# Will this change to a Trainium2 kernel pass its check?

The kernel runs 3 model parts in a row (bertl, olmo1, exaone) on the 8 cores of one Trainium2 chip. It is written with Tile and Bass and kept as a source tree under src/, which a build step joins into one file. The check builds it, runs it in the instruction-level simulator with the race detector on, and compares the outputs with a reference. The source before the change passes.

## The change

~~~diff
--- a/src/bertl/chain.py
+++ b/src/bertl/chain.py
@@ -21,12 +21,12 @@
         *(step(f"sc{h}", at(attn.scores, h), "q k", "sc") for h in heads),
         *(step(f"T{h}", at(attn.flip, h), f"sc{h}", "T") for h in heads),
         step("V0", at(attn.mix, 0), "T0 v", "V"),
-        step("V1", at(attn.mix, 1), "T1 V0", "V", wire=6.5),
+        step("V1", at(attn.mix, 1), "T1 <V0", "V", wire=6.5),
         step("o", norm.project, "V1 own"),
         step("ln1m", norm.ln1_mean, "o"),
         step("ln1v", norm.ln1_var, "ln1m", wire=7.5),
-        *(step(f"up{m}", at(mlp.up, m), f"up{m - 1}" if m else "ln1v", "up") for m in range(FT)),
-        *(step(f"down{m}", at(mlp.down, m), f"down{m - 1}" if m else f"up{FT - 1}", "down", 8.0 * (m == KT - 1)) for m in range(KT)),
+        *(step(f"up{m}", at(mlp.up, m), "ln1v" + f" <up{m - 1}" * (m > 0), "up") for m in range(FT)),
+        *(step(f"down{m}", at(mlp.down, m), f"up{FT - 1}" + f" <down{m - 1}" * (m > 0), "down", 8.0 * (m == KT - 1)) for m in range(KT)),
         step("fold", norm.fold, f"down{KT - 1}"),
         step("ln2m", norm.ln2_mean, "fold"),
         step("ln2v", norm.ln2_var, "ln2m"),
--- a/src/common/order.py
+++ b/src/common/order.py
@@ -12,7 +12,7 @@
     wire: float = 0.0
 def maker(layer, stream, costs):
     def step(name, run, needs="", kind=None, wire=0.0):
-        full = lambda n: n if "." in n else f"{layer}.{n}.{stream}"
+        full = lambda n: n if "." in n else f"<{layer}.{n[1:]}.{stream}" if n[0] == "<" else f"{layer}.{n}.{stream}"
         row = costs[kind or name]
         row = row if not isinstance(row, dict) else row[stream]
         return Step(full(name), lambda k: run(k, stream), tuple(full(n) for n in needs.split()), *row, wire)
@@ -23,7 +23,7 @@
     assert sorted(known) == sorted(plain), set(known) ^ set(plain)
     at = {n: i for i, n in enumerate(names)}
     for s in steps:
-        assert all(at[n] < at[s.name] for n in s.needs), s
+        assert all(at[n.lstrip("<")] < at[s.name] for n in s.needs), s
     return [known[n] if n[0] != "+" else Step(f"warm{i}", lambda k, n=int(n): warm(k, n)) for i, n in enumerate(names)]
 def after(tc, inst, other, sync=True):
     kind = mybir.DependencyClass.Sync if sync else mybir.DependencyClass.NoSync
--- a/src/olmo1/chain.py
+++ b/src/olmo1/chain.py
@@ -26,17 +26,18 @@
     steps += [step("v", qkv.v, "flat")]
     steps += [step("o", oproj.oproj, "V0 V1", wire=6.0), step("fold", norm.fold, "o"), step("lnm", norm.ln_mean, "fold")]
     steps += [step("lnv", norm.ln_var, "lnm", wire=6.0 if a else 8.0)]
-    last = "lnv"
+    last = ""
     if not a:
-        steps += [step("gu", mlp.first, last)]
-        last = "gu"
+        steps += [step("gu", mlp.first, "lnv")]
+        last = " <gu"
     for m in range(0 if a else 2, FT):
         for n in "gu":
-            steps += [step(f"{n}{m}", lambda k, s, n=n, m=m: mlp.half(k, s, n, m), last, "half")]
-            last = f"{n}{m}"
+            steps += [step(f"{n}{m}", lambda k, s, n=n, m=m: mlp.half(k, s, n, m), "lnv" + last, "half")]
+            last = f" <{n}{m}"
+    last = ""
     for m in range(KT):
-        steps += [step(f"down{m}", at(mlp.down, m), last, "down", (5.5 if a else 4.5) * (m % PIECE[s] == PIECE[s] - 1))]
-        last = f"down{m}"
+        steps += [step(f"down{m}", at(mlp.down, m), f"u{FT - 1}" + last, "down", (5.5 if a else 4.5) * (m % PIECE[s] == PIECE[s] - 1))]
+        last = f" <down{m}"
     for i in range(KT // PIECE[s]):
         steps += [step(f"out{i}", at(out.out, i), f"down{(i + 1) * PIECE[s] - 1}", "out", 7.0 if a else 0.0)]
         steps += [step(f"tok{i}", at(out.tokens, i), f"out{i}" + (" e.sc" if a else ""), "tok", 30.0 if a else 5.5)]
--- a/src/order.py
+++ b/src/order.py
@@ -1,17 +1,17 @@
 ORDER = """
-+10 b.flip.A b.flip.B b.own.A b.own.B b.vectors b.q.A b.k.A b.k.B b.sc0.A b.v.A b.sc1.A b.T0.A b.q.B b.T1.A b.V0.A
-b.sc0.B b.V1.A b.v.B b.sc1.B b.T0.B b.V0.B b.T1.B b.V1.B +6 b.o.A b.ln1m.A +3 b.ln1v.A b.o.B +2 b.ln1m.B +3 b.ln1v.B
-+14 b.up0.A b.up1.A b.up2.A b.up3.A b.up0.B b.down0.A b.up1.B b.down1.A b.up2.B b.down2.A b.up3.B b.down3.A b.down0.B
-b.down4.A b.down1.B b.down5.A b.down2.B b.down6.A b.down3.B o.tables b.down7.A b.down4.B b.down5.B b.down6.B b.down7.B
-e.flip0 e.flip1 e.flip2 e.flip3 b.fold.A +3 b.ln2m.A +3 b.ln2v.A +3 b.fold.B +3 o.hnm.A +3 b.ln2m.B +3 o.hnv.A +3
-e.flip4 e.flip5 e.flip6 e.flip7 b.ln2v.B +6 o.hnm.B +3 o.hnv.B +3 o.flat.A +3 o.k1.A o.q1.A o.q0.A o.k0.A o.sc1.A
-o.v.A o.sc0.A o.T1.A o.V1.A o.T0.A o.V0.A o.flat.B o.o.A +3 o.q1.B o.k1.B o.q0.B o.fold.A +3 o.lnm.A +2 o.sc1.B
-o.lnv.A o.k0.B o.v.B o.T1.B o.sc0.B o.V1.B o.g0.A o.u0.A o.T0.B o.g1.A o.V0.B o.u1.A o.g2.A o.o.B o.u2.A o.g3.A o.u3.A
-o.g4.A o.u4.A o.fold.B o.g5.A o.u5.A o.lnm.B o.g6.A o.u6.A o.lnv.B o.g7.A o.u7.A o.down0.A o.down1.A o.down2.A
-o.down3.A o.down4.A o.down5.A o.down6.A o.down7.A o.down8.A o.down9.A o.down10.A o.down11.A o.down12.A o.down13.A
-o.down14.A o.down15.A o.gu.B o.out0.A o.g2.B o.u2.B o.g3.B o.u3.B e.qkv o.g4.B o.u4.B e.qT b.out.A o.g5.B e.sc b.out.B
-o.tok0.A o.u5.B o.g6.B e.pT o.u6.B e.mix o.g7.B o.u7.B o.down0.B o.down1.B o.down2.B o.down3.B e.o o.down4.B o.down5.B
-o.down6.B o.down7.B o.down8.B o.down9.B o.down10.B e.norm o.out0.B o.tok0.B o.down11.B o.down12.B e.gu o.out1.B
-o.tok1.B o.down13.B e.down o.down14.B o.down15.B o.out2.B o.tok2.B e.fold e.norm2 o.out3.B o.tok3.B e.out
++10 b.flip.B b.flip.A b.own.A b.own.B b.vectors b.q.A b.k.A b.sc0.A b.k.B b.sc1.A b.v.A b.T0.A b.q.B b.T1.A b.V0.A
+b.V1.A b.sc0.B b.sc1.B b.v.B b.T0.B +1 b.T1.B b.V0.B b.o.A b.V1.B b.ln1m.A +2 b.ln1v.A +9 b.o.B b.ln1m.B +1 b.up0.A
+b.ln1v.B b.up1.A b.up2.A b.up3.A b.down0.A b.down1.A b.down2.A b.down3.A b.down4.A b.down5.A b.up0.B b.up1.B b.up2.B
+b.up3.B b.down6.A b.down7.A b.down0.B b.down1.B b.down2.B b.down3.B o.tables +14 b.down4.B b.down5.B b.down6.B
+b.down7.B e.flip0 e.flip1 e.flip2 e.flip3 b.fold.A +2 b.ln2m.A +2 b.ln2v.A b.fold.B o.hnm.A b.ln2m.B o.hnv.A b.ln2v.B
++5 o.hnm.B +2 o.hnv.B e.flip4 e.flip5 e.flip6 e.flip7 o.flat.A +1 o.k1.A o.k0.A o.q0.A o.q1.A o.v.A o.sc0.A o.sc1.A +2
+o.T0.A o.T1.A o.V0.A o.V1.A o.flat.B o.o.A o.k0.B o.q0.B o.q1.B o.k1.B o.sc0.B o.fold.A o.sc1.B o.v.B o.lnm.A o.T0.B
+o.T1.B o.lnv.A o.V0.B o.V1.B o.o.B o.g0.A o.u0.A o.g1.A o.u1.A o.g2.A o.u2.A o.g3.A o.u3.A o.g4.A o.fold.B o.u4.A
+o.g5.A o.lnm.B o.u5.A o.g6.A o.u6.A o.lnv.B o.g7.A o.u7.A o.down0.A o.down1.A o.down2.A o.down3.A o.down4.A o.down5.A
+o.down6.A o.down7.A o.down8.A o.down9.A o.down10.A o.down11.A o.down12.A o.down13.A o.down14.A o.down15.A o.gu.B
+o.out0.A o.g2.B o.u2.B o.g3.B e.qkv o.u3.B o.g4.B e.qT o.u4.B b.out.B b.out.A e.sc o.g5.B o.u5.B e.pT o.g6.B e.mix
+o.tok0.A o.u6.B o.g7.B o.u7.B e.o o.down0.B o.down1.B o.down2.B o.down3.B o.down4.B o.down5.B e.norm o.down6.B
+o.out0.B o.down7.B o.tok0.B e.gu o.down8.B e.down o.down9.B o.down10.B o.down11.B o.down12.B o.down13.B o.down14.B
+o.down15.B o.out2.B o.out1.B o.tok2.B e.fold o.tok1.B e.norm2 o.out3.B o.tok3.B e.out
 """.split()
 
~~~

## Review

The diff rewrites the ORDER list in src/order.py and adds a "<" prefix to needs in both chain.py files. Which lines of src/ read ORDER, the needs field of a Step, or strip the "<" prefix?

~~~text
$ grep -rnE 'ORDER|\.needs|lstrip|order\.|import.*order|warm\(|def after|after\(' src
src/schedule.py:7:from src.order import ORDER
src/schedule.py:45:    order = arrange(parts(), ORDER, warm.rounds)
src/common/stream.py:1:from src.common import order
src/common/stream.py:14:            order.after(k.tc, section, self.gate)
src/common/order.py:26:        assert all(at[n] < at[s.name] for n in s.needs), s
src/common/order.py:27:    return [known[n] if n[0] != "+" else Step(f"warm{i}", lambda k, n=int(n): warm(k, n)) for i, n in enumerate(names)]
src/common/order.py:28:def after(tc, inst, other, sync=True):
src/order.py:1:ORDER = """
src/build.py:187:        order.append(name)
~~~

The grep showed ORDER read at src/schedule.py:45 and needs read at src/common/order.py:26, inside an assertion, so the "<" edges appear to act in that assertion. How does src/schedule.py use the arranged order, and what does it do before and after each step?

~~~text
$ cat -n src/schedule.py | sed -n '1,75p'
1	from src.bertl import chain as b, inp as b_inp, load as b_load, plan as b_plan
2	from src.common import consts, vectors, warm
3	from src.common.order import Step, arrange
4	from src.common.types import ENG
5	from src.exaone import chain as e, load as e_load, plan as e_plan
6	from src.exaone.config import VECTORS as E_VECTORS
7	from src.order import ORDER
8	from src.olmo1 import chain as o, fold as o_fold, load as o_load, out as o_out, plan as o_plan
9	from src.olmo1.config import KIN, VECTORS as O_VECTORS
10	EVENTS = {
11	    "b.q.A": (3, "o.fetch", "e.kraw"),
12	    "b.o.B": (0, "e.tables"),
13	    "b.up1.A": (5,),
14	    "b.fold.B": (2,),
15	    "o.q1.B": (2,),
16	    "o.fold.A": (2,),
17	    "o.g0.A": (2,),
18	    "o.fold.B": (0, "e.wqkv"),
19	    "o.g2.B": (0, "e.v"),
20	    "o.g3.B": (0, "e.wo"),
21	    "o.g4.B": (0, "e.wg"),
22	    "o.g5.B": (0, "e.wd"),
23	    "o.g6.B": (0, "e.wu"),
24	}
25	DRIP = "b.up0.A"
26	BERTL_WIRE = [f"{n}.{s}" for n in ("b.recvm", "b.hT", "b.recvd", "o.hn") for s in "AB"], {}, 8
27	OLMO1_WIRE = (
28	    ["o.recv.A", "o.recv.B", "o.h2.A", "o.h2.B", "e.mixA", "e.yA"],
29	    dict(y0_A=(8, 48, 1024), y0_B=(8, 48, 1024)) | o_out.drams(),
30	    24,
31	)
32	def begin(k, order):
33	    names = [f"bertl_{n}" for n in b_load.VECTORS] + [f"olmo1_{n}" for n in O_VECTORS] + [f"exaone_{n}" for n in E_VECTORS]
34	    k.at_olmo1 = k.folded = 0
35	    b_load.first(k, [s.name[-1] for s in order if s.name.startswith("b.flip")])
36	    consts.build(k)
37	    vectors.load(k, names)
38	    b_load.second(k)
39	    b_inp.own(k)
40	    k.wire.open(*BERTL_WIRE)
41	def parts():
42	    first = [Step("b.vectors", vectors.flip, ("b.flip.A", "b.flip.B"), 0.3, 0.3, 0.0, 0.5)]
43	    return [*first, *o.tables(), *(s for x in "AB" for s in b.chain(x) + o.chain(x)), *e.chain(), *e.flips()]
44	def steps():
45	    order = arrange(parts(), ORDER, warm.rounds)
46	    return [Step("start", lambda k: begin(k, order))] + order + [Step("end", lambda k: None)]
47	def drips(order):
48	    names = [s.name for s in order]
49	    return names[names.index(DRIP) :][: 3 * KIN]
50	def starts(order):
51	    out, left = {}, o_load.chunks()
52	    for s in order:
53	        n, *names = EVENTS.get(s.name, (0,))
54	        out |= dict.fromkeys([c[0] for c in left[:n]] + names, s.name)
55	        left = left[n:]
56	        if s.name in ("o.hnv.A", "o.hnv.B"):
57	            out["wire"] = s.name
58	    assert not left
59	    d = drips(order)
60	    return out | {"o.foldq": d[0], **{f"o.folded_{x}": d[i * KIN + KIN - 1] for i, x in enumerate("qkv")}, "o.foldedv": d[-1]}
61	def bufs(order):
62	    start = starts(order)
63	    return consts.bufs("start", "end") + vectors.bufs("start", "end") + b_plan.bufs() + o_plan.bufs(start) + e_plan.bufs(start)
64	def event(k, name):
65	    if name == "o.fetch":
66	        o_load.fetch_tables(k)
67	    elif name == "e.tables":
68	        e_load.tables(k)
69	    else:
70	        e_load.loads(k)[name[2:]]()
71	def run(k, order):
72	    drip, start = drips(order), starts(order)
73	    with k.tc.manual_schedule(engines={ENG.PE, ENG.Activation, ENG.DVE}):
74	        for s in order:
75	            k.first = None
~~~

Lines 35, 47 to 60 and 61 to 63 showed that the order decides the first loads by flip, the drips counted from b.up0.A, and the start steps passed to o_plan and e_plan. What does run at line 71 do for each step, and where are the bufs placed?

~~~text
$ cat -n src/schedule.py | sed -n '71,120p'
71	def run(k, order):
72	    drip, start = drips(order), starts(order)
73	    with k.tc.manual_schedule(engines={ENG.PE, ENG.Activation, ENG.DVE}):
74	        for s in order:
75	            k.first = None
76	            s.run(k)
77	            if s.name == start["wire"]:
78	                k.wire.close()
79	                k.wire.open(*OLMO1_WIRE)
80	            if s.name in drip:
81	                o_fold.drip(k)
82	            n, *names = EVENTS.get(s.name, (0,))
83	            k.stream.gate = k.first or k.stream.gate
84	            o_load.load(k, n)
85	            for x in names:
86	                event(k, x)
87	        k.wire.close()
~~~

Line 61 of src/schedule.py builds bufs from plan files with step names as start and end. Which lines of src/ construct a Buf or place it by order, and which lines give a step name as the start or the end?

~~~text
$ grep -rnE 'Buf\(|schedule\.bufs|bufs\(|def place|arena' src
src/olmo1/plan.py:1:from src.common.arena import Buf, both
src/olmo1/plan.py:16:        out.append(Buf(buf, (rows[name], cut.stop - cut.start), BF, start[buf], end))
src/olmo1/plan.py:18:def bufs(start):
src/olmo1/plan.py:20:        Buf("o.wc", (KIN, 3, 2 * P), BF, start["o.foldq"], QKV),
src/olmo1/plan.py:21:        Buf("o.ft", (2, 2 * P), F32, start["o.foldq"], start["o.foldedv"]),
src/olmo1/plan.py:22:        Buf("o.rtok", (4, 2, P), BF, start["o.fetch"], "o.tables"),
src/olmo1/plan.py:23:        Buf("o.cos", (4 * P,), BF, "o.tables", QKV),
src/olmo1/plan.py:24:        Buf("o.sin", (4 * P,), BF, "o.tables", QKV),
src/olmo1/plan.py:25:        Buf("o.k", (2, 4 * P), BF, QKV, (*both("o.sc0"), *both("o.sc1"))),
src/olmo1/plan.py:26:        Buf("o.v", (4, 2 * P), BF, both("o.v"), (*both("o.V0"), *both("o.V1"))),
src/olmo1/plan.py:33:            out.append(Buf(f"o.{name}.{s}", free, dtype, full(first), full(last), rows))
src/olmo1/plan.py:36:        out.append(Buf(f"o.hn.{s}", (CORES, KIN * own), BF, "start", f"o.flat.{s}"))
src/olmo1/plan.py:48:        out.append(Buf(f"o.recv.{s}", (CORES, KT * own), BF, start["wire"], "e.fold" if s == "A" else LAST))
src/olmo1/plan.py:52:        out.append(Buf(f"o.sums.{s}", (3, own), F32, f"b.ln2v.{s}", f"o.lnv.{s}"))
src/olmo1/plan.py:54:        out.append(Buf(f"o.h2.{s}", (CORES, KT * own), BF, start["wire"], "e.norm" if s == "A" else "o.u7.B"))
src/olmo1/plan.py:62:            out.append(Buf(f"o.ytok{i}.{s}", (PIECE[s] * P,), BF, f"o.tok{i}.{s}", (f"o.tok{i}.{s}", "e.o") if s == "A" else "end", own))
src/main.py:4:from src.common.arena import Arena, Banks
src/main.py:15:        pool = stack.enter_context(tc.sbuf_pool(name="arena", bufs=1))
src/main.py:17:        arena = Arena(pool, schedule.bufs(order), [s.name for s in order])
src/main.py:18:        schedule.run(Kit(tc, ins, outs, arena, Banks(psum)), order)
src/bertl/plan.py:2:from src.common.arena import Buf, both
src/bertl/plan.py:4:def bufs():
src/bertl/plan.py:6:        Buf("b.wqkv", (3, KT, P), BF, "start", ("b.q.A", "b.k.A", "b.v.A", "b.q.B", "b.k.B", "b.v.B")),
src/bertl/plan.py:7:        Buf("b.wo", (KT, KT * P), BF, "start", both("b.o")),
src/bertl/plan.py:8:        Buf("b.wup", (KT, FT * P), BF, "start", both(f"b.up{FT - 1}")),
src/bertl/plan.py:9:        Buf("b.wdn", (FT, KT * P), BF, "start", both(f"b.down{KT - 1}")),
src/bertl/plan.py:14:            out.append(Buf(f"b.{name}.{s}", free, dtype, at(first), at(last), rows))
src/bertl/plan.py:38:        out.append(Buf(f"b.y.{s}", (KT, OWN), BF, f"b.ln2v.{s}", (f"o.fold.{s}", f"b.out.{s}")))
src/bertl/plan.py:39:        out.append(Buf(f"b.ytok.{s}", (KT * P,), BF, f"b.out.{s}", "e.mix", OWN))
src/schedule.py:61:def bufs(order):
src/schedule.py:63:    return consts.bufs("start", "end") + vectors.bufs("start", "end") + b_plan.bufs() + o_plan.bufs(start) + e_plan.bufs(start)
src/common/kit.py:7:    def __init__(self, tc, ins, outs, arena, banks):
src/common/kit.py:9:        self.sb, self.banks, self.turn, self.first = arena, banks, 0, None
src/common/arena.py:28:def place(bufs, steps):
src/common/consts.py:2:from src.common.arena import Buf
src/common/consts.py:5:def bufs(first, last):
src/common/consts.py:7:        Buf("c.ident", (P,), BF, first, last),
src/common/consts.py:8:        *(Buf(f"c.avg{n}", (P,), F32, first, last) for n in (8, 16)),
src/common/consts.py:9:        *(Buf(f"c.avgh{n}", (P,), BF, first, last) for n in (8, 16)),
src/common/consts.py:10:        *(Buf(n, (1,), F32, first, last) for n in EPS),
(87 lines in all)
~~~

Line 17 of src/main.py showed Arena built from schedule.bufs(order) and the step names, and src/schedule.py lines 74 to 86 run the steps in ORDER. How does src/common/arena.py place the buffers, what does it assert, and who orders reuse of an address?

~~~text
$ cat -n src/common/arena.py | sed -n '1,80p'
1	import random
2	from dataclasses import dataclass
3	from src.common.types import BF, F32, P, SIZE, prod
4	LIMIT = 204 * 1024
5	BANK = 2048
6	BANKS = dict(
7	    sc=(0, 1, 2),
8	    z=(2,),
9	    tr=(3, 4),
10	    mm=(5, 6),
11	    st=(7,),
12	    mlp=(0, 1, 5, 6),
13	    ex=(2, 3),
14	)
15	@dataclass
16	class Buf:
17	    name: str
18	    free: tuple
19	    dtype: object
20	    first: object
21	    last: object
22	    rows: int = P
23	    @property
24	    def bytes(self):
25	        return -(-prod(self.free) * SIZE[self.dtype] // 64) * 64
26	def both(step):
27	    return f"{step}.A", f"{step}.B"
28	def place(bufs, steps):
29	    when = {s: i for i, s in enumerate(steps)}
30	    at = lambda x: [when[s] for s in ((x,) if isinstance(x, str) else x)]
31	    span = {b.name: (min(at(b.first)), max(at(b.last))) for b in bufs}
32	    assert len(span) == len(bufs), "a name is used twice"
33	    assert all(lo <= hi for lo, hi in span.values()), [n for n, (lo, hi) in span.items() if lo > hi]
34	    length = lambda b: span[b.name][1] - span[b.name][0] + 1
35	    size = lambda b: (-b.bytes * length(b) ** 0.5, span[b.name][0])
36	    orders = [lambda b: (span[b.name][0], -b.bytes), lambda b: (-b.bytes * length(b), span[b.name][0]), size, lambda b: (-b.bytes, span[b.name][0])]
37	    best = min((fill(sorted(bufs, key=o), span) for o in orders), key=lambda x: x[0])
38	    rng = random.Random(1)
39	    for _ in range(300):
40	        if best[0] <= LIMIT:
41	            break
42	        noise = {b.name: rng.uniform(0.5, 1.5) for b in bufs}
43	        best = min(best, fill(sorted(bufs, key=lambda b: size(b)[0] * noise[b.name]), span), key=lambda x: x[0])
44	    return best
45	def fill(bufs, span):
46	    done, out, top = [], {}, 0
47	    for b in bufs:
48	        lo, hi = span[b.name]
49	        at = 0
50	        for start, end in sorted((out[o.name], out[o.name] + o.bytes) for o in done if span[o.name][0] <= hi and lo <= span[o.name][1]):
51	            if at + b.bytes <= start:
52	                break
53	            at = max(at, end)
54	        out[b.name] = at
55	        top = max(top, at + b.bytes)
56	        done.append(b)
57	    return top, out
58	class Arena:
59	    def __init__(self, pool, bufs, steps):
60	        self.pool, self.bufs = pool, {b.name: b for b in bufs}
61	        (top, self.at), self.tiles = place(bufs, steps), {}
62	        assert top <= LIMIT, f"the plan takes {top} bytes"
63	    def __getitem__(self, name):
64	        if name not in self.tiles:
65	            b = self.bufs[name]
66	            self.tiles[name] = self.pool.tile([b.rows, *b.free], b.dtype, name=name.replace(".", "_"), offset=self.at[name])
67	        return self.tiles[name]
68	class Banks:
69	    def __init__(self, pool):
70	        self.pool, self.turn, self.count = pool, dict.fromkeys(BANKS, 0), 0
71	    def get(self, use, free, dtype=F32, rows=P):
72	        assert prod(free) * SIZE[dtype] <= BANK
73	        ring = BANKS[use]
74	        bank = ring[self.turn[use] % len(ring)]
75	        self.turn[use] += 1
76	        self.count += 1
77	        return self.pool.tile([rows, *free], dtype, name=f"{use}{bank}_{self.count}", offset=bank * BANK)
~~~

src/bertl/plan.py line 38 ends b.y at o.fold and b.out, and line 39 ends b.ytok at e.mix. Both lie among steps that the diff moves. Which start and end steps do the bertl buffers have, and does the new order keep each end after the last reader?

~~~text
$ cat -n src/bertl/plan.py | sed -n '1,42p'
1	from src.bertl.config import FT, KT, OWN, T
2	from src.common.arena import Buf, both
3	from src.common.types import BF, CORES, F32, P
4	def bufs():
5	    out = [
6	        Buf("b.wqkv", (3, KT, P), BF, "start", ("b.q.A", "b.k.A", "b.v.A", "b.q.B", "b.k.B", "b.v.B")),
7	        Buf("b.wo", (KT, KT * P), BF, "start", both("b.o")),
8	        Buf("b.wup", (KT, FT * P), BF, "start", both(f"b.up{FT - 1}")),
9	        Buf("b.wdn", (FT, KT * P), BF, "start", both(f"b.down{KT - 1}")),
10	    ]
11	    for s in "AB":
12	        def add(name, free, dtype, first, last, rows=P):
13	            at = lambda x: tuple(map(at, x)) if isinstance(x, tuple) else x if x == "start" or "." in x else f"b.{x}.{s}"
14	            out.append(Buf(f"b.{name}.{s}", free, dtype, at(first), at(last), rows))
15	        add("xtok", (T // P, KT * P), BF, "start", "flip")
16	        add("xT", (KT, T), BF, "flip", ("q", "k", "v"))
17	        add("xo", (KT * P,), BF, "start", "own", OWN)
18	        add("xown", (KT, OWN), BF, "own", "o")
19	        add("q", (T,), BF, "q", ("sc0", "sc1"))
20	        add("k", (T,), BF, "k", ("sc0", "sc1"))
21	        add("v", (3, P), BF, "v", "V1")
22	        for h in range(2):
23	            add(f"pT{h}", (3, T), BF, f"T{h}", f"V{h}")
24	            for i in range(3):
25	                add(f"p{h}{i}", (T,), BF, f"sc{h}", f"T{h}")
26	        add("st", (6, 4), F32, ("sc0", "sc1"), ("sc0", "sc1"))
27	        add("mix", (T,), BF, "V0", "o")
28	        add("recvm", (CORES, OWN), BF, "start", "o")
29	        add("sendd", (CORES, KT * OWN), BF, "down0", "fold")
30	        add("recvd", (CORES, KT * OWN), BF, "start", "fold")
31	        add("h", (KT, OWN), F32, "ln1v", "ln2m")
32	        add("c", (KT, OWN), F32, "ln1m", "ln2v")
33	        add("sq", (KT, OWN), BF, "ln1m", "ln2v")
34	        add("sums", (3, OWN), F32, "o", "ln2v")
35	        add("hb", (KT * OWN,), BF, "ln1v", f"up{FT - 1}")
36	        add("hT", (CORES, KT * OWN), BF, "start", f"up{FT - 1}")
37	        add("hid", (FT, T), BF, "up0", f"down{KT - 1}")
38	        out.append(Buf(f"b.y.{s}", (KT, OWN), BF, f"b.ln2v.{s}", (f"o.fold.{s}", f"b.out.{s}")))
39	        out.append(Buf(f"b.ytok.{s}", (KT * P,), BF, f"b.out.{s}", "e.mix", OWN))
40	    return out
~~~

src/olmo1/plan.py lines 16 to 62 use start and end steps such as o.tok, e.fold, o.u7.B and LAST, and the diff reorders o.out and o.tok pieces of stream B. Which end steps are given, and does a later step in the new order still touch such a buffer?

~~~text
$ cat -n src/olmo1/plan.py | sed -n '1,66p'
1	from src.common.arena import Buf, both
2	from src.common.types import BF, CORES, F32, P
3	from src.olmo1.config import FT, KIN, KT, OWN, PIECE, TOKENS
4	from src.olmo1.load import chunks
5	LAST = f"o.out{KT // PIECE['B'] - 1}.B"
6	QKV = tuple(f"o.{n}.{s}" for n in ("q0", "q1", "k0", "k1", "v") for s in "AB")
7	def weights(start):
8	    rows = dict(w_q=KT, w_k=KT, w_v=KT, w_o=2, w_gate=KT, w_up=KT, w_down=FT)
9	    out = []
10	    for buf, name, cut in chunks():
11	        if name in ("w_gate", "w_up"):
12	            m = cut.stop // P - 1
13	            end = (f"o.u{m}.A", f"o.u{m}.B" if m > 1 else "o.gu.B")
14	        else:
15	            end = start["o.folded_" + name[2]] if name in ("w_q", "w_k", "w_v") else both("o.o" if name == "w_o" else f"o.down{cut.stop // P - 1}")
16	        out.append(Buf(buf, (rows[name], cut.stop - cut.start), BF, start[buf], end))
17	    return out
18	def bufs(start):
19	    out = weights(start) + [
20	        Buf("o.wc", (KIN, 3, 2 * P), BF, start["o.foldq"], QKV),
21	        Buf("o.ft", (2, 2 * P), F32, start["o.foldq"], start["o.foldedv"]),
22	        Buf("o.rtok", (4, 2, P), BF, start["o.fetch"], "o.tables"),
23	        Buf("o.cos", (4 * P,), BF, "o.tables", QKV),
24	        Buf("o.sin", (4 * P,), BF, "o.tables", QKV),
25	        Buf("o.k", (2, 4 * P), BF, QKV, (*both("o.sc0"), *both("o.sc1"))),
26	        Buf("o.v", (4, 2 * P), BF, both("o.v"), (*both("o.V0"), *both("o.V1"))),
27	    ]
28	    for s in "AB":
29	        n, own, pieces = TOKENS[s], OWN[s], KT // PIECE[s]
30	        gu = "g0" if s == "A" else "gu"
31	        def add(name, free, dtype, first, last, rows=P):
32	            full = lambda x: tuple(map(full, x)) if isinstance(x, tuple) else f"o.{x}.{s}"
33	            out.append(Buf(f"o.{name}.{s}", free, dtype, full(first), full(last), rows))
34	        add("zin", (KIN, own), F32, "hnm", "hnv")
35	        add("hb", (KIN * own,), BF, "hnv", "flat")
36	        out.append(Buf(f"o.hn.{s}", (CORES, KIN * own), BF, "start", f"o.flat.{s}"))
37	        add("flat", (KIN, n), BF, "flat", ("v", "q0", "q1", "k0", "k1"))
38	        add("q", (2, n), BF, ("q0", "q1"), ("sc0", "sc1"))
39	        add("rt", (2, n), F32, ("q0", "q1", "k0", "k1"), ("q0", "q1", "k0", "k1"))
40	        add("st", (6, 4), F32, ("sc0", "sc1"), ("sc0", "sc1"))
41	        for h in range(2):
42	            for i in range(n // P):
43	                add(f"p{h}{i}", (4 * P,), BF, f"sc{h}", f"T{h}")
44	            add(f"pT{h}", (4, n), BF, f"T{h}", f"V{h}")
45	        add("mix", (2, n), BF, ("V0", "V1"), "o")
46	        add("sendo", (CORES, KT * own), BF, "o", "fold")
47	        add("sendd", (CORES, KT * own), BF, "down0", f"out{pieces - 1}")
48	        out.append(Buf(f"o.recv.{s}", (CORES, KT * own), BF, start["wire"], "e.fold" if s == "A" else LAST))
49	        add("z", (KT, own), F32, "fold", f"out{pieces - 1}")
50	        add("c", (KT, own), F32, "lnm", "lnv")
51	        add("sq", (KT, own), BF, "hnm", "lnv")
52	        out.append(Buf(f"o.sums.{s}", (3, own), F32, f"b.ln2v.{s}", f"o.lnv.{s}"))
53	        add("h2b", (KT * own,), BF, "lnv", gu)
54	        out.append(Buf(f"o.h2.{s}", (CORES, KT * own), BF, start["wire"], "e.norm" if s == "A" else "o.u7.B"))
55	        if s == "A":
56	            add("h2k", (KT, n), BF, "g0", "u7")
57	        for i in range(2):
58	            add(f"t{i}", (n,), F32, gu, "u7")
59	        add("hid", (FT, n), BF, gu, f"down{KT - 1}")
60	        add("y", (KT, own), BF, "out0", f"tok{pieces - 1}")
61	        for i in range(pieces):
62	            out.append(Buf(f"o.ytok{i}.{s}", (PIECE[s] * P,), BF, f"o.tok{i}.{s}", (f"o.tok{i}.{s}", "e.o") if s == "A" else "end", own))
63	    return out
~~~

The arena asks for disjoint addresses only for overlapping spans, and the spans read are ordered steps. Open hazards: PSUM banks held across newly interleaved steps, wire counts, arena size, queue blocking. Which steps take which bank ring, and which lines wait, send or open the wire?

~~~text
$ grep -rnE 'banks\.get\(|wire\.(send|wait|need|get|recv|open|close|[a-z]+)\(|class Wire' src
src/olmo1/norm.py:14:    k.wire.gather(k.sb[f"o.hn.{s}"][:], hb[:])
src/olmo1/norm.py:32:        k.wire.gather(k.sb[f"o.h2.{s}"][:, :, at * own : (at + n) * own], out)
src/olmo1/out.py:12:        k.wire.gather(k.sb["o.h2.A"][:], y[:].rearrange("p k t -> p (k t)"))
src/olmo1/out.py:22:    k.wire.gather(buf[:, :, :], tok[:], "R p f -> S R p f")
src/olmo1/oproj.py:9:        k.wire.scatter(k.sb[f"o.recv.{s}"][:, :, cut], buf[:, :, cut])
src/bertl/norm.py:27:    k.wire.gather(k.sb[f"b.hT.{s}"][:], hb[:])
src/bertl/mlp.py:15:        k.wire.scatter(k.sb[f"b.recvd.{s}"][:], k.sb[f"b.sendd.{s}"][:])
src/bertl/attn.py:30:        k.wire.scatter(k.sb[f"b.recvm.{s}"][:], out[:].rearrange("p (c t) -> p c t", c=CORES))
src/bertl/out.py:10:    k.wire.gather(buf[:, :, :], tok[:], "R p f -> S R p f")
src/schedule.py:40:    k.wire.open(*BERTL_WIRE)
src/schedule.py:78:                k.wire.close()
src/schedule.py:79:                k.wire.open(*OLMO1_WIRE)
src/schedule.py:87:        k.wire.close()
src/common/kit.py:15:        return self.banks.get(use, free, dtype, rows)
src/common/exchange.py:3:class Wire:
src/exaone/mlp.py:17:    k.wire.gather(k.sb["o.recv.A"][:], k.sb["e.d"][:])
src/exaone/attn.py:49:    k.wire.gather(k.sb["e.mixA"][:], k.sb["e.mixT"][:])
src/exaone/oproj.py:11:    k.wire.gather(k.sb["e.yA"][:], k.sb["e.y"][:])
~~~

The list showed gathers and scatters, but no bank readers because kit.py line 15 wraps Banks.get. The new order puts o.out2.B ahead of o.out1.B and o.tok2.B ahead of o.tok1.B, named in the diff. How does Wire in src/common/exchange.py count and wait per transfer, and does it assume a fixed sequence?

~~~text
$ cat -n src/common/exchange.py | sed -n '1,80p'
1	from contextlib import ExitStack
2	from src.common.types import BF, CORES, GROUP
3	class Wire:
4	    def __init__(self, k):
5	        self.k, self.cc, self.stack, self.turn = k, None, None, 0
6	    def open(self, names, drams, count):
7	        k, self.stack, self.turn = self.k, ExitStack(), 0
8	        self.drams = {n: k.nc.dram_tensor(n, list(shape), BF) for n, shape in drams.items()}
9	        outs = [k.sb[n][:] for n in names] + [d[tuple(slice(None) for _ in d.shape)] for d in self.drams.values()]
10	        self.cc = self.stack.enter_context(k.tc.collective(replica_groups=GROUP, shared_outs=outs, sems=count))
11	    def close(self):
12	        self.stack.close()
13	    def send(self, dst, src, **pattern):
14	        sem = self.cc.sems[self.turn]
15	        self.turn += 1
16	        inc = self.cc.remote_dma_broadcast_einops(dst, src, remote_sem=sem, **pattern)
17	        self.cc.wait_inc(sem, inc, acquire=[dst])
18	    def gather(self, dst, src, pattern="R p f -> S p R f"):
19	        self.send(dst, src, repeat=pattern)
20	    def scatter(self, dst, src, pattern="R p S f -> S p R f"):
21	        self.send(dst, src, rearrange=pattern)
22	def to_owners(k, send, ps, m, kts):
23	    view = send.rearrange("p c (m t) -> p c m t", m=kts)
24	    k.copy(view[:, :, m, :], ps.rearrange("p (c t) -> p c t", c=CORES))
25	def side_by_side(k, out, got, pieces=2):
26	    kts, n = out.shape[1], out.shape[1] // pieces
27	    src = got.rearrange("p c (k t) -> p k c t", k=kts)
28	    dst = out.rearrange("p k (c t) -> p k c t", c=CORES)
29	    for i in range(pieces):
30	        k.copy(dst[:, i * n : (i + 1) * n], src[:, i * n : (i + 1) * n])
~~~

exchange.py lines 13 to 17 give each send its own semaphore by turn and name it in a wait_inc with the destination in acquire, so those counts do not depend on the piece order. Arena.py line 68 keeps PSUM rings that a reordering rotates differently. Which steps take each ring, which keep a tile on k across steps, and where do the ordered flips load?

~~~text
$ grep -rnE '[(=]"(sc|z|tr|mm|st|mlp|ex)"|, "(sc|z|tr|mm|st|mlp|ex)"|k\.[a-z_0-9]+(\[[^]]*\])? \+?= |setattr|def first' src
src/olmo1/chain.py:24:        steps += [step(f"sc{h}", at(attn.scores, h), f"q{h} k{h} " + other(f"k{h}"), "sc"), step(f"T{h}", at(attn.flip, h), f"sc{h}", "T")]
src/olmo1/norm.py:18:        ps = k.bank("mm", (KIN, own))
src/olmo1/norm.py:23:    z, c, sums, sq = (k.sb[f"o.{n}.{s}"] for n in ("z", "c", "sums", "sq"))
src/olmo1/mlp.py:20:    ps = k.bank("mlp", (CORES, OWN[s]))
src/olmo1/mlp.py:23:def first(k, s):
src/olmo1/mlp.py:24:    jobs = [(n, m, k.bank("mlp", (CORES, OWN[s]))) for m in range(2) for n in "gu"]
src/olmo1/mlp.py:32:    ps = k.bank("mlp", (TOKENS[s],))
src/olmo1/attn.py:9:        ps, row = k.bank("sc", (4 * P,)), st[:, h * 3 + i, :]
src/olmo1/attn.py:22:        tr = k.bank("tr", (keys, n, P), BF)
src/olmo1/attn.py:32:    ps = k.bank("mm", (TOKENS[s],))
src/olmo1/plan.py:40:        add("st", (6, 4), F32, ("sc0", "sc1"), ("sc0", "sc1"))
src/olmo1/plan.py:49:        add("z", (KT, own), F32, "fold", f"out{pieces - 1}")
src/olmo1/fold.py:6:    k.folded += 1
src/olmo1/load.py:14:    k.at_olmo1 += n
src/olmo1/load.py:24:        ps = k.bank("tr", (4, P), BF)
src/olmo1/qkv.py:17:    w, flat, ps = k.sb["o.wc"], k.sb[f"o.flat.{s}"], k.bank("mm", (TOKENS[s],))
src/olmo1/qkv.py:23:        ps = k.bank("mm", (2 * P,))
src/olmo1/out.py:8:    ps = k.bank("mm", (PIECE[s], own))
src/olmo1/out.py:17:        ps = k.bank("tr", (n * P,), BF, own)
src/olmo1/oproj.py:13:        ps = k.bank("mlp", (TOKENS[s],))
src/bertl/chain.py:21:        *(step(f"sc{h}", at(attn.scores, h), "q k", "sc") for h in heads),
src/bertl/norm.py:12:    ps = k.held["b.z", s] = k.bank("z", (KT, OWN))
src/bertl/norm.py:30:    h, ps = k.sb[f"b.h.{s}"], k.bank("mm", (KT, OWN))
src/bertl/mlp.py:6:    w, hid, ps = k.sb["b.wup"], k.sb[f"b.hid.{s}"], k.bank("mlp", (CORES, OWN))
src/bertl/mlp.py:11:    w, hid, ps = k.sb["b.wdn"], k.sb[f"b.hid.{s}"], k.bank("mlp", (T,))
src/bertl/attn.py:6:    q, key, st = (k.sb[f"b.{n}.{s}"] for n in ("q", "k", "st"))
src/bertl/attn.py:10:        ps = k.bank("sc", (T,))
src/bertl/attn.py:19:        tr = k.bank("tr", (3, n, P), BF)
src/bertl/attn.py:25:    v, out, pT, ps = k.sb[f"b.v.{s}"], k.sb[f"b.mix.{s}"], k.sb[f"b.pT{h}.{s}"], k.bank("mm", (T,))
src/bertl/plan.py:26:        add("st", (6, 4), F32, ("sc0", "sc1"), ("sc0", "sc1"))
src/bertl/load.py:6:def first(k, streams):
src/bertl/inp.py:22:        ps = k.bank(("tr", "sc")[kt % 2], (T,), BF)
src/bertl/inp.py:29:    ps = k.bank("tr", (KT, OWN), BF)
src/bertl/qkv.py:5:    w, xT, ps = k.sb["b.wqkv"], k.sb[f"b.xT.{s}"], k.bank("mm", (T,))
src/bertl/qkv.py:15:    w, xT, ps = k.sb["b.wqkv"], k.sb[f"b.xT.{s}"], k.bank("mm", (3, P))
src/bertl/out.py:5:    ps = k.bank("tr", (KT * P,), BF, OWN)
src/schedule.py:34:    k.at_olmo1 = k.folded = 0
src/schedule.py:75:            k.first = None
src/common/warm.py:4:    ps = k.bank("st", (4, P))
src/common/vectors.py:8:    k.vectors = {}
(57 lines in all)
~~~

The grep showed src/bertl/norm.py line 12 storing a tile of ring z, bank 2 by arena.py line 8, in k.held, while sc and ex also include bank 2. It listed 57 lines and printed 40, so the list is incomplete. When is held read, and can a step in the new order take bank 2 before that?

~~~text
$ cat -n src/bertl/norm.py | sed -n '1,60p'
1	from src.bertl.config import KT, NEXT, OWN
2	from src.common import norms, reduce, vectors
3	from src.common.types import P
4	from src.common.vectors import column
5	EPS = "c.eps5"
6	def flat(a):
7	    return a.rearrange("p k t -> p (k t)")
8	def three(k, s):
9	    return (k.sb[f"b.{n}.{s}"][:] for n in ("c", "sums", "sq"))
10	def project(k, s):
11	    w, mix = k.sb["b.wo"], k.sb[f"b.recvm.{s}"]
12	    ps = k.held["b.z", s] = k.bank("z", (KT, OWN))
13	    k.mm(flat(ps[:]), k.sb["c.ident"][:], flat(k.sb[f"b.xown.{s}"][:]), True, False)
14	    vectors.add(k, ps, "bertl_b_o", False)
15	    for m in range(KT):
16	        k.chain(ps[:, m, :], [(w[:, kt, m * P : (m + 1) * P], mix[:, kt, :]) for kt in range(KT)], start=False, stop=m == KT - 1)
17	    norms.sums(k, ps[:], k.sb[f"b.sums.{s}"])
18	def ln1_mean(k, s):
19	    c, sums, sq = three(k, s)
20	    norms.center(k, c, k.held.pop(("b.z", s))[:], sums, sq)
21	def ln1_var(k, s):
22	    nc, hb, (c, sums, sq) = k.nc, k.sb[f"b.hb.{s}"], three(k, s)
23	    norms.scale(k, c, c, sums, sq, EPS)
24	    bias = norms.along(column(k, "bertl_b_a"), OWN)
25	    nc.vector.tensor_mul(c, c, norms.along(column(k, "bertl_g_a"), OWN))
26	    nc.vector.tensor_add(hb[:].rearrange("p (k t) -> p k t", k=KT), c, bias)
27	    k.wire.gather(k.sb[f"b.hT.{s}"][:], hb[:])
28	    nc.gpsimd.tensor_add(k.sb[f"b.h.{s}"][:], c, bias)
29	def fold(k, s):
30	    h, ps = k.sb[f"b.h.{s}"], k.bank("mm", (KT, OWN))
31	    reduce.fold(k, flat(ps[:]), k.sb[f"b.recvd.{s}"], stop=False)
32	    vectors.add(k, ps, "bertl_b_down", True)
33	    k.nc.vector.tensor_add(h[:], h[:], ps[:])
34	    norms.sums(k, h[:], k.sb[f"b.sums.{s}"])
35	def ln2_mean(k, s):
36	    c, sums, sq = three(k, s)
37	    norms.center(k, c, k.sb[f"b.h.{s}"][:], sums, sq)
38	def ln2_var(k, s):
39	    nc, y, (c, sums, sq) = k.nc, k.sb[f"b.y.{s}"], three(k, s)
40	    norms.scale(k, c, c, sums, sq, EPS)
41	    nc.vector.tensor_mul(c, c, norms.along(column(k, "bertl_g_m"), OWN))
42	    nc.vector.tensor_add(y[:], c, norms.along(column(k, "bertl_b_m"), OWN))
43	    entry = y[:, :, OWN - NEXT[s] :]
44	    norms.sums(k, entry, k.sb[f"o.sums.{s}"])
~~~

Held is set in project and popped in ln1_mean; in the new order b.V1.B lies between b.o.A and b.ln1m.A and src/bertl/attn.py line 25 showed it using ring mm, so bank 2 is not taken there. Does src/olmo1/out.py depend on the sequence of out and tok pieces, given o.out2.B now precedes o.out1.B?

~~~text
$ cat -n src/olmo1/out.py | sed -n '1,40p'
1	from src.common import reduce
2	from src.common.types import BF, P
3	from src.olmo1.config import FIRST, KT, OWN, PIECE, TOKENS
4	def tiles(s, i):
5	    return slice(i * PIECE[s], (i + 1) * PIECE[s])
6	def out(k, s, i):
7	    y, z, own, cut = k.sb[f"o.y.{s}"], k.sb[f"o.z.{s}"], OWN[s], tiles(s, i)
8	    ps = k.bank("mm", (PIECE[s], own))
9	    reduce.fold(k, ps[:].rearrange("p k t -> p (k t)"), k.sb[f"o.recv.{s}"][:, :, cut.start * own : cut.stop * own])
10	    k.nc.vector.tensor_add(y[:, cut, :], ps[:], z[:, cut, :])
11	    if s == "A":
12	        k.wire.gather(k.sb["o.h2.A"][:], y[:].rearrange("p k t -> p (k t)"))
13	def tokens(k, s, i):
14	    y, tok, own, cut = k.sb[f"o.y.{s}"], k.sb[f"o.ytok{i}.{s}"], OWN[s], tiles(s, i)
15	    n = min(8, PIECE[s])
16	    for at in range(0, PIECE[s], n):
17	        ps = k.bank("tr", (n * P,), BF, own)
18	        for kt in range(n):
19	            k.flip(ps[:, kt * P : (kt + 1) * P], y[:, cut.start + at + kt, :])
20	        k.copy(tok[:, at * P : (at + n) * P], ps[:])
21	    buf, first = k.wire.drams[f"y1_{s}{i}"], FIRST[s]
22	    k.wire.gather(buf[:, :, :], tok[:], "R p f -> S R p f")
23	    dst = k.outs[1][first : first + TOKENS[s], cut.start * P : cut.stop * P]
24	    k.nc.sync.dma_start(out=dst, in_=buf[:, :, :].rearrange("c t d -> (c t) d"))
25	def drams():
26	    return {f"y1_{s}{i}": (8, OWN[s], PIECE[s] * P) for s in "AB" for i in range(KT // PIECE[s])}
~~~

Pieces are independent: out.py lines 9, 10, 14, 19 and 21 use a separate cut, column range, token tile and dram per piece. Still open: bank use in src/exaone, cut from the bank list, matters because o.tok1.B (ring tr, banks 3 and 4) now lies between e.fold and e.norm2, and ring ex holds banks 2 and 3. Arena total and bertl/load.py were not worked out. Does the changed kernel pass?

## Verdict

1. The change reorders ORDER; the "<" needs were found read in the assertion at src/common/order.py:26, which strips the mark. 2. Lifetimes: arena.py:31 computes spans from the new order and line 50 compares them. Ends read in both plans still follow: b.ytok ends at e.mix after b.out.A and b.out.B; o.y.B and o.recv.B end with piece 3, which stays last. Closed for those; the total against LIMIT (arena.py:62) was not computed, so out of memory is open. 3. Drip: schedule.py:49 now counts from b.up0.A with b.ln1v.B inside the window; spans follow through line 60. Load contents were not read, so this is likely safe. 4. Held bank: bertl/norm.py:12 holds bank 2 until line 20. The new order puts b.V1.B between b.o.A and b.ln1m.A; attn.py:25 uses ring mm, banks 5 and 6. Closed. 5. Wire: exchange.py:14-17 gives each send its own semaphore and wait, and b.out still follows the reopening at o.hnv.B. Closed for counts. 6. Pieces: olmo1/out.py:9-22 separates each piece of stream B, so out2 before out1 is harmless. 7. Heaviest risk: o.tok1.B takes bank 3 or 4 between e.fold and e.norm2, and ring ex includes bank 3. src/exaone was not read, so it stays open, weighed as unlikely. 8. The changed flip load order in src/bertl/load.py is open too. Outcome: likely passes.

Forecast: passes.

## The check

~~~text
tile_stack_bertl_olmo1_exaone.py: 46 modules, 1324 lines
Relative error of output 0 in the simulator: 3.108e-03
Relative error of output 1 in the simulator: 5.667e-03
Relative error of output 2 in the simulator: 8.535e-03
1 passed
~~~

## What the pass rests on

The check passed with relative errors of 3.108e-03, 5.667e-03 and 8.535e-03, so the open bank and memory questions did not fire. In the new order b.V1.B runs while b.z of stream A is held in bank 2. Does src/bertl/attn.py mix take and finish its own mm bank inside one step?

~~~text
$ cat -n src/bertl/attn.py | sed -n '1,36p'
1	from src.bertl.config import CORES, HD, HEADS, T
2	from src.common import softmax
3	from src.common.types import ALU, BF, P
4	from src.common.vectors import column
5	def scores(k, s, h):
6	    q, key, st = (k.sb[f"b.{n}.{s}"] for n in ("q", "k", "st"))
7	    part = slice(h * HD, (h + 1) * HD)
8	    rows = [st[:, h * 3 + i, :] for i in range(3)]
9	    for i in range(3):
10	        ps = k.bank("sc", (T,))
11	        k.mm(ps[:], q[part, i * P : (i + 1) * P], key[part, :], True, True)
12	        softmax.top(k, ps[:], rows[i])
13	        softmax.weigh(k, k.sb[f"b.p{h}{i}.{s}"][:], ps[:], rows[i])
14	    for i in range(3):
15	        softmax.divide(k, k.sb[f"b.p{h}{i}.{s}"][:], rows[i], "svs"[i])
16	def flip(k, s, h):
17	    pT = k.sb[f"b.pT{h}.{s}"]
18	    for first, n, engine in ((0, 2, "v"), (2, 1, "s")):
19	        tr = k.bank("tr", (3, n, P), BF)
20	        for i in range(n):
21	            for j in range(3):
22	                k.flip(tr[:, j, i, :], k.sb[f"b.p{h}{first + i}.{s}"][:, j * P : (j + 1) * P])
23	        k.copy(pT[:, :, first * P : (first + n) * P], tr[:].rearrange("p j i t -> p j (i t)"), engine)
24	def mix(k, s, h):
25	    v, out, pT, ps = k.sb[f"b.v.{s}"], k.sb[f"b.mix.{s}"], k.sb[f"b.pT{h}.{s}"], k.bank("mm", (T,))
26	    part = slice(h * HD, (h + 1) * HD)
27	    k.chain(ps[part, :], [(v[:, j, part], pT[:, j, :]) for j in range(3)])
28	    k.nc.vector.tensor_scalar(out=out[part, :], in0=ps[part, :], scalar1=column(k, "bertl_b_v")[part, :], scalar2=None, op0=ALU.add)
29	    if h == HEADS - 1:
30	        k.wire.scatter(k.sb[f"b.recvm.{s}"][:], out[:].rearrange("p (c t) -> p c t", c=CORES))
~~~

Lines 24 to 30 show mix taking one mm bank, filling it and reading it at line 28 inside the same step, so a ring change there would put V1 of B into another bank while b.z of A, read once at norm.py line 17, still has its read in b.ln1m.A to come. How does Tile treat a new tile over an offset whose older tile has a later reader?

~~~text
$ grep -rnE 'waiting for tile slot|potentially conflicting|def release|overlap|implicit.*releas' lib/concourse
(library or docs, not printed)
~~~

The results in lib named release at tile_rust.pyi line 174 and a pool dependency stub at tile_pool_deps_rust.pyi line 15, and gave no rule for offsets; they did not answer. Do the docs pages say what happens when a pool tile is requested over an offset still held by a tile with a later read?

~~~text
$ grep -rnE 'offset=|releas' docs
(library or docs, not printed)
~~~

The docs grep pointed to docs/trainium-docs/programming-models/02-tile.md lines 48 to 61, which say that tiles with offsets may overlap and that the first write of such a tile waits for the users of tiles written before it on the same bytes. What do those lines say when the older tile still has a reader after that write?

~~~text
$ cat -n docs/trainium-docs/programming-models/02-tile.md | sed -n '46,66p'
(library or docs, not printed)
~~~

The lines say that the first write of a tile placed with offset= waits for the last use of tiles written before it on the same bytes. Line 28 of attn.py runs on nc.vector. Which engine reads the held tile in norms.center, called at src/bertl/norm.py line 20?

~~~text
$ cat -n src/common/norms.py | sed -n '1,40p'
1	from src.common.types import ACT, ALU, AX
2	def spread(v, n):
3	    return v.unsqueeze(1).broadcast_to([v.shape[0], n, v.shape[1]])
4	def along(v, t):
5	    return v.unsqueeze(2).broadcast_to([v.shape[0], v.shape[1], t])
6	def mean(k, out, z):
7	    kts = z.shape[1]
8	    k.chain(out, [(k.sb[f"c.avgh{kts}"][:], z[:, i, :]) for i in range(kts)])
9	def root(k, out, var, eps):
10	    k.act(out=out, in_=var, func=ACT.Ln, bias=k.sb[eps][: out.shape[0], :])
11	    k.act(out=out, in_=out, func=ACT.Exp, scale=-0.5)
12	def sums(k, z, s):
13	    k.nc.vector.tensor_reduce(out=s[:, 0, :], in_=z.rearrange("p k t -> p t k"), axis=AX.X, op=ALU.add)
14	def center(k, c, z, s, sq):
15	    kts, t = z.shape[1:]
16	    ps = k.bank("st", (t,))
17	    k.mm(ps[:], k.sb[f"c.avg{kts}"][:], s[:, 0, :], True, True)
18	    k.nc.vector.tensor_copy(out=s[:, 1, :], in_=ps[:])
19	    k.nc.vector.tensor_sub(c, z, spread(s[:, 1, :], kts))
20	    k.act(out=sq, in_=c, func=ACT.Square)
21	def scale(k, out, c, s, sq, eps):
22	    ps = k.bank("st", (c.shape[2],))
23	    mean(k, ps[:], sq)
24	    root(k, s[:, 2, :], ps[:], eps)
25	    k.nc.vector.tensor_mul(out, c, spread(s[:, 2, :], c.shape[1]))
~~~

norms.py line 19 reads the held tile on nc.vector, after a matmul at line 17. In the new order both stand behind b.V1.B, whose line 28 in attn.py also runs on nc.vector. With mix on ring z, does the write of b.V1.B wait for a read that stands behind it?

attn.py line 25 puts the mix tile in ring mm, banks 5 and 6, so b.V1.B, which the new order places between b.o.A and b.ln1m.A, leaves b.z of A alone in bank 2. On ring z its first matmul must wait for the last use of b.z of A, the tensor_sub at norms.py line 19. That read needs the matmul at line 17 and stands on nc.vector behind line 28 of mix, both in manual order. Tile's scheduler should then find a cycle at the build. In the old order b.V1.B preceded b.o.A, so the same patch would likely have passed there.

~~~diff
--- a/src/bertl/attn.py
+++ b/src/bertl/attn.py
@@ -22,7 +22,7 @@
                 k.flip(tr[:, j, i, :], k.sb[f"b.p{h}{first + i}.{s}"][:, j * P : (j + 1) * P])
         k.copy(pT[:, :, first * P : (first + n) * P], tr[:].rearrange("p j i t -> p j (i t)"), engine)
 def mix(k, s, h):
-    v, out, pT, ps = k.sb[f"b.v.{s}"], k.sb[f"b.mix.{s}"], k.sb[f"b.pT{h}.{s}"], k.bank("mm", (T,))
+    v, out, pT, ps = k.sb[f"b.v.{s}"], k.sb[f"b.mix.{s}"], k.sb[f"b.pT{h}.{s}"], k.bank("z", (T,))
     part = slice(h * HD, (h + 1) * HD)
     k.chain(ps[part, :], [(v[:, j, part], pT[:, j, :]) for j in range(3)])
     k.nc.vector.tensor_scalar(out=out[part, :], in0=ps[part, :], scalar1=column(k, "bertl_b_v")[part, :], scalar2=None, op0=ALU.add)
~~~

Deadlock at the build: Tile's scheduler reports the b.V1.B tile in bank 2 waiting for the slot of the b.z tile of stream A, whose last read at norms.py line 19 stands behind b.V1.B.

~~~text
tile_stack_bertl_olmo1_exaone.py: 46 modules, 1324 lines
E   concourse.bass_interp.DeadlockException: Deadlock detected!
E   Tile o_wg2_1248 (needed by I-3729, InstRemoteWaitInc from src/common/stream.py:10) is waiting for a slot of tag 'offset=102400 bytes=8192 bufs=1 align_bytes=32' of pool 'arena' (bufs=1); all of that tag's slots are held by o_wk_336.
E   Tile o_wg3_1600 (needed by I-3739, InstRemoteWaitInc from src/common/stream.py:10) is waiting for a slot of tag 'offset=143360 bytes=8192 bufs=1 align_bytes=32' of pool 'arena' (bufs=1); live tiles on the bytes of that tag's free slots: b_hT_B_185, o_wq_331.
E   Tile o_wd2_1911 (needed by I-3759, InstRemoteWaitInc from src/common/stream.py:10) is waiting for a slot of tag 'offset=118784 bytes=8192 bufs=1 align_bytes=32' of pool 'arena' (bufs=1); all of that tag's slots are held by o_wo_879.
E   Tile e_v_2525 (needed by I-3774, InstRemoteWaitInc from src/common/stream.py:10) is waiting for a slot of tag 'offset=86016 bytes=16384 bufs=1 align_bytes=32' of pool 'arena' (bufs=1); live tiles on the bytes of that tag's free slots: o_wg0_884, o_wu0_889.
E   Tile o_wu2_1253 (needed by I-3734, InstRemoteWaitInc from src/common/stream.py:10) is waiting for a slot of tag 'offset=110592 bytes=8192 bufs=1 align_bytes=32' of pool 'arena' (bufs=1); live tiles on the bytes of that tag's free slots: b_recvd_A_186, o_rtok_346.
E   Tile o_wg1_894 (needed by I-3719, InstRemoteWaitInc from src/common/stream.py:10) is waiting for a slot of tag 'offset=69632 bytes=8192 bufs=1 align_bytes=32' of pool 'arena' (bufs=1); live tiles on the bytes of that tag's free slots: b_recvm_B_183, b_v_B_568, b_xown_B_314.
E   Tile z2_52_682 (needed by I-683, InstMatmult from src/common/kit.py:17) is waiting for a slot of tag 'offset=4096 bytes=2048 bufs=1 align_bytes=32' of pool 'banks' (bufs=1); all of that tag's slots are held by z2_51_606.
E   If the tiles on a line above must be live at the same time, raise bufs= for their tag or give some of them another tag.
E   If tiles on the same bytes must be live at the same time, give one of them other bytes, for example with offset= or a larger ring window.
Core 0 deadlocked waiting for tile slot o_wg2_1248 (space=SB, bytes=1048576, tag=Some("offset=102400 bytes=8192 bufs=1 align_bytes=32_arena_95")) in I-3729
Core 0 deadlocked waiting for tile slot o_wg3_1600 (space=SB, bytes=1048576, tag=Some("offset=143360 bytes=8192 bufs=1 align_bytes=32_arena_95")) in I-3739
Core 0 deadlocked waiting for tile slot o_wd2_1911 (space=SB, bytes=1048576, tag=Some("offset=118784 bytes=8192 bufs=1 align_bytes=32_arena_95")) in I-3759
Core 0 deadlocked waiting for tile slot e_v_2525 (space=SB, bytes=2097152, tag=Some("offset=86016 bytes=16384 bufs=1 align_bytes=32_arena_95")) in I-3774
Core 0 deadlocked waiting for tile slot o_wu2_1253 (space=SB, bytes=1048576, tag=Some("offset=110592 bytes=8192 bufs=1 align_bytes=32_arena_95")) in I-3734
Core 0 deadlocked waiting for tile slot o_wg1_894 (space=SB, bytes=1048576, tag=Some("offset=69632 bytes=8192 bufs=1 align_bytes=32_arena_95")) in I-3719
Core 0 deadlocked waiting for tile slot z2_52_682 (space=PSUM, bytes=262144, tag=Some("offset=4096 bytes=2048 bufs=1 align_bytes=32_banks_98")) in I-683
(cores stuck: [0]; every core's waits and its program are in check.log)
1 failed
~~~

## Why

The new order puts b.V1.B between b.o.A and b.ln1m.A. A's b.z tile, taken in bank 2 at src/bertl/norm.py line 12, has its last read in b.ln1m.A, at src/common/norms.py line 19. src/bertl/attn.py line 25 gives mix ring mm, banks 5 and 6, so b.V1.B leaves bank 2 alone, and the check passed. With mix on ring z, Tile's scheduler stopped the build: z2_52_682, needed by a matmul, waited for a slot held by z2_51_606, which fits b.V1.B waiting for A's b.z, whose last read stands behind it. Both printed runs share the new order, its flip load order and the banks of src/exaone, so they isolate none of these. In the two versions that passed, no step between a stream's b.o and b.ln1m took bank 2; with b.V1.B taking it there, the build deadlocked.

Read before the verdict: src/schedule.py:1-75, src/schedule.py:71-120, src/common/arena.py:1-80, src/bertl/plan.py:1-42, src/olmo1/plan.py:1-66, src/common/exchange.py:1-80, src/bertl/norm.py:1-60, src/olmo1/out.py:1-40.
